# Will this change to a Trainium2 kernel pass its check?

The kernel runs 3 model parts in a row (internvit, dcn, santa) on the 8 cores of one Trainium2 chip. It is written with Tile and Bass and kept as a source tree under src/, which a build step joins into one file. The check builds it, runs it in the instruction-level simulator with the race detector on, and compares the outputs with a reference. The source before the change passes.

## The change

~~~diff
--- a/src/common/exchange.py
+++ b/src/common/exchange.py
@@ -1,41 +1,60 @@
+from collections import Counter
 from contextlib import contextmanager
 from concourse import mybir
 from concourse.replica_groups import get_cc_xor_peer_info, get_hbm_peer
 from src.common.types import CORES, GROUPS
 class Line:
     def __init__(self, tc, cc):
-        self.tc, self.cc, self.used = tc, cc, 0
+        self.tc, self.cc, self.used, self.sent, self.sources = tc, cc, 0, None, []
+        self.broadcasts, self.single = 0, Counter()
     def _sem(self):
         self.used += 1
         return self.cc.sems[self.used - 1]
+    def keep_count(self):
+        self.sent = self._sem()
+    def _broadcast(self, out, mine, **pattern):
+        sem = self._sem()
+        if self.sent:
+            self.broadcasts += self.tc.nc.gpsimd.remote_dma_broadcast_local_sem_inc
+            self.sources.append(mine)
+        return sem, self.cc.remote_dma_broadcast_einops(out, mine, remote_sem=sem, local_sem=self.sent, **pattern)
+    def _single(self, arm, to, out, mine, sem):
+        if self.sent:
+            self.single[arm] += bin(to["dma_engine_mask"]).count("1")
+        self.cc.remote_dma(out, mine, remote_sem=sem, local_sem=self.sent, **to)
     def gather(self, out, mine, pattern, **wait):
-        sem = self._sem()
-        inc = self.cc.remote_dma_broadcast_einops(out[:], mine[:], remote_sem=sem, repeat=pattern)
+        sem, inc = self._broadcast(out[:], mine[:], repeat=pattern)
         self.cc.wait_inc(sem, inc, acquire=[out[:]], **wait)
     def meet(self, flags, flag):
         self.gather(flags, flag, "R p c -> S p R c", block_collective=True)
     def swap(self, out, mine, pattern):
-        sem = self._sem()
-        inc = self.cc.remote_dma_broadcast_einops(out[:], mine[:], remote_sem=sem, rearrange=pattern)
+        sem, inc = self._broadcast(out[:], mine[:], rearrange=pattern)
         self.cc.wait_inc(sem, inc, acquire=[out[:]])
     def to_sibling(self, out, mine):
         sem = self._sem()
+        self.sources += [mine] if self.sent else []
         for arm in self.tc.SwitchCoreId([mybir.EngineType.Pool], n=128):
             peer = get_hbm_peer(arm.pa)
-            self.cc.remote_dma(out, mine, remote_sem=sem, pid=peer.peer_pid, routing_id=peer.peer_routing_id, dma_engine_mask=peer.peer_dma_mask)
+            to = dict(pid=peer.peer_pid, routing_id=peer.peer_routing_id, dma_engine_mask=peer.peer_dma_mask)
+            self._single(arm.logical, to, out, mine, sem)
         self.cc.wait_inc(sem, 16, acquire=[out])
     def to_first(self, *items):
         sem = self._sem()
+        self.sources += [mine for _, mine, _ in items] if self.sent else []
         route = lambda core, rank, node: get_cc_xor_peer_info(core, rank, node_id_4=node)
         total = sum(bin(route(r, r, 0).peer_dma_mask).count("1") for r in range(1, CORES))
         for arm in self.tc.SwitchCoreId([mybir.EngineType.Pool], n=128):
             rank = arm.logical % CORES
             if rank:
-                to = route(arm.logical, rank, arm.node_id_4)
+                peer = route(arm.logical, rank, arm.node_id_4)
+                to = dict(pid=peer.peer_pid, routing_id=peer.peer_routing_id, dma_engine_mask=peer.peer_dma_mask)
                 for slot, mine, _ in items:
-                    self.cc.remote_dma(slot(rank), mine, remote_sem=sem, pid=to.peer_pid, routing_id=to.peer_routing_id, dma_engine_mask=to.peer_dma_mask)
+                    self._single(arm.logical, to, slot(rank), mine, sem)
             else:
                 self.cc.wait_inc(sem, total * len(items), acquire=[every[:] for _, _, every in items])
+    def finish(self):
+        for arm in self.tc.SwitchCoreId([mybir.EngineType.Pool], n=128):
+            self.cc.wait_inc(self.sent, self.broadcasts + self.single[arm.logical], acquire_for_writing=self.sources, block_collective=True)
 class Exchange:
     def __init__(self, k):
         self.k = k
--- a/src/dcn/cross0.py
+++ b/src/dcn/cross0.py
@@ -56,7 +56,7 @@
     pp = k.arena.pp
     with k.flows.section("dcn_first") as f:
         const = weights.columns(k, f, d, pp[0][:, 0, :].bitcast(BF16))
-        f.finish(f.pe.tick(warm(k, pp[1][:, 0, :], 36)), k.c.ones, pp[1])
+        f.finish(f.pe.tick(warm(k, pp[1][:, 0, :], 60)), k.c.ones, pp[1])
         a = First(k, f, d, d.parts[0])
         a.cross(const)
         a.deep(const)
--- a/src/dcn/cross1.py
+++ b/src/dcn/cross1.py
@@ -23,32 +23,37 @@
         self.crossed = f.dve.tick(nc.vector.tensor_add(p.x2[:], p.x2[:], p.x1[:]))
         f.finish(self.crossed, p.x1, p.own, p.x2)
     def total(self, *free):
-        k, f, p, nc = self.k, self.f, self.p, self.k.nc
+        k, f, p = self.k, self.f, self.p
         f.pe.wait(*free)
-        s = f.pe.tick(accumulate(k, self.z2, ((k.c.ident[:], p.d2got[:, r, :]) for r in range(8))))
-        f.finish(s, p.d2got)
-        f.act.wait(s)
-        self.summed = f.act.tick(nc.scalar.activation(p.h2[:], self.z2, ACT.Relu, bias=k.tail.col(cfg.N + "b_d2", 0)))
+        self.shares = f.pe.tick(accumulate(k, self.z2, ((k.c.ident[:], p.d2got[:, r, :]) for r in range(8))))
+        f.finish(self.shares, p.d2got)
+    def hidden(self):
+        k, f, p = self.k, self.f, self.p
+        f.act.wait(self.shares)
+        self.summed = f.act.tick(k.nc.scalar.activation(p.h2[:], self.z2, ACT.Relu, bias=k.tail.col(cfg.N + "b_d2", 0)))
         f.finish(self.summed, p.h2)
     def turn(self, *free):
-        k, f, p, nc = self.k, self.f, self.p, self.k.nc
+        k, f, p = self.k, self.f, self.p
         f.pe.wait(self.crossed, *free)
         out = [self.turned[:, 256 * b + P * m : 256 * b + P * m + P] for b in range(p.blocks) for m in range(2)]
-        tm = self.rows = f.pe.tick(turn(k, out, [p.x2[:, m, p.block(b)] for b in range(p.blocks) for m in range(2)], exact=True))
-        f.finish(tm, p.x2)
-        sm = statistics(k, f, p.st[0 : p.rows], self.turned, p.blocks, tm)
+        self.rows = f.pe.tick(turn(k, out, [p.x2[:, m, p.block(b)] for b in range(p.blocks) for m in range(2)], exact=True))
+        f.finish(self.rows, p.x2)
+    def statistics(self):
+        k, f, p, nc = self.k, self.f, self.p, self.k.nc
+        sm = statistics(k, f, p.st[0 : p.rows], self.turned, p.blocks, self.rows)
         f.finish(sm, p.st)
-        f.act.wait(tm, sm)
+        f.act.wait(self.rows, sm)
         self.kept = f.act.tick(nc.scalar.copy(p.xp[0 : p.rows].rearrange("p b c -> p (b c)"), self.turned))
         f.finish(self.kept, p.xp)
+    def all(self):
+        for step in (self.cross, self.total, self.hidden, self.turn, self.statistics):
+            step()
 def run_a(k, d, m):
     pp = k.arena.pp
     with k.flows.section("dcn_second_a") as f:
         k.nc.scalar.preload_act_table_set(LOG_EXP)
         a = Second(k, f, d, d.parts[0], pp[2][:, 0, :], pp[2][:, 1, :], pp[2][:, 0, :])
-        a.cross()
-        a.total()
-        a.turn()
+        a.all()
         out, _ = share(k, f, d.parts[1])
         out, shared = share(k, f, d.parts[2], *out)
         done = down(k, f, m, pp[3], None, range(8))
@@ -67,24 +72,12 @@
         f.finish(done, m.hid, k.stream.slot("down2"), k.stream.slot("down3"))
         share_b(k, f, m, pp[3], done)
         f.finish(turn_own(k, f, m.y0A, m.y0rA, pp[0][:, 0, :]), pp[0])
-class PartB:
-    def __init__(self, k, f, d, banks):
-        self.d, self.b = d, Second(k, f, d, d.parts[1], *banks)
-    def product(self):
-        self.b.cross()
-    def rest(self):
-        self.b.total()
-        self.b.turn(self.b.read)
-        self.b.f.finish(self.b.crossed, self.d.cols2)
-        return self.b.summed, self.b.kept
 def run_c(k, d):
     pp = k.arena.pp
     with k.flows.section("dcn_second_c") as f:
         k.nc.scalar.preload_act_table_set(LOG_EXP)
         c = Second(k, f, d, d.parts[2], pp[1][:, 0, :], pp[1][:, 1, :], pp[1][:, 0, :])
-        c.cross()
-        c.total()
-        c.turn()
+        c.all()
         f.finish(c.read, d.cols2)
         f.finish(c.summed, pp[1], d.cols2)
         f.finish(c.kept, pp[1])
--- a/src/santa/mlp.py
+++ b/src/santa/mlp.py
@@ -1,20 +1,23 @@
 import concourse.bass as bass
-from src.dcn.cross1 import PartB
+from src.dcn.cross1 import Second
 from src.dcn.rows import turn_own
 from src.santa.down import down
 from src.santa.up import Norm, spread, up
 def run_up(k, s, d, vm):
     pp, nc = k.arena.pp, k.nc
     with k.flows.section("santa_up") as f:
-        part, turned = PartB(k, f, d, [pp[3][:, 0, :], pp[3][:, 1, :], pp[3][:, 0, :]]), []
-        rows = spread(k, f, s, pp[2], part.product)
+        b, turned = Second(k, f, d, d.parts[1], pp[3][:, 0, :], pp[3][:, 1, :], pp[3][:, 0, :]), []
+        rows = spread(k, f, s, pp[2], b.cross)
         k.stream.issue(f, "sd3", rows)
         norm = Norm(k, f, s, rows, pp[2])
         banks = [pp[i // 2][:, i % 2, :].rearrange("p (m q) -> p m q", m=2) for i in range(4)]
-        own = lambda: turned.append(turn_own(k, f, vm.y0B, vm.y0rB, pp[3][:, 1, :], *marks))
-        marks = []
-        between = {2: [lambda: marks.extend(part.rest())], 5: [own]}
-        hid = up(k, f, s, norm, banks, between)
+        b.total()
+        b.turn(b.read)
+        def behind():
+            b.hidden()
+            b.statistics()
+            turned.append(turn_own(k, f, vm.y0B, vm.y0rB, pp[3][:, 1, :], b.summed))
+        hid = up(k, f, s, norm, banks, behind)
         f.sp.wait(norm.h[4])
         f.dve.wait(*turned)
         for half, y0r in (("A", vm.y0rA), ("B", vm.y0rB)):
@@ -24,8 +27,9 @@
         for i in range(2):
             m = f.dve.tick(nc.vector.tensor_copy(s.res[:, i : i + 1, :], blocks[:, bass.ds(k.pid + 8 * i, 1), :]))
         f.finish(m, s.res, s.yall)
-        for mark in (*marks, *turned):
+        for mark in (b.kept, *turned):
             f.finish(mark, pp[3])
+        f.finish(b.crossed, k.tail.cols)
         f.finish(norm.last, pp[2], s.mv, s.st3all)
         f.finish(norm.h[15], s.tt, s.rs, k.c.eps5)
         f.finish(hid[-1], pp[0], pp[1], s.hid, k.tail.cols)
--- a/src/santa/up.py
+++ b/src/santa/up.py
@@ -25,7 +25,7 @@
         m = self.last = f.dve.tick(nc.vector.tensor_tensor(t, t, self.rows[:, 1, 0:192], ALU.mult))
         f.act.wait(m)
         self.h[j] = f.act.tick(nc.scalar.activation(s.h[:, j, :], t, ACT.Identity, bias=k.tail.col(cfg.N + "b_m", j), scale=k.tail.col(cfg.N + "g_m", j)))
-def up(k, f, s, norm, banks, between):
+def up(k, f, s, norm, banks, behind):
     nc = k.nc
     w = [k.stream.view(f"su{j}") for j in range(4)]
     def mul(m, j):
@@ -35,10 +35,9 @@
         f.pe.wait(norm.h[j])
         for m in range(8):
             mul(m, j)
-        for work in between.get(j, ()):
-            work()
     for j in range(12, 16):
         norm.block(j)
+    behind()
     k.stream.ready(f.pe, "su3")
     out = []
     for bank in range(4):
--- a/src/schedule.py
+++ b/src/schedule.py
@@ -14,7 +14,7 @@
     pp, tiles = k.arena.pp, arrivals(v, m, d, s)
     att = Attend(k, v, (pp[0], pp[3]), [pp[2][:, i, :] for i in range(2)], [pp[1][:, i, :] for i in range(2)])
     ln1.padding(k, v)
-    with k.x.line(len(tiles), [t[:] for t in tiles]) as line:
+    with k.x.line(len(tiles) + 1, [t[:] for t in tiles]) as line:
         internvit(k, line, v, m, d, s, att)
         dcn(k, line, m, d, s)
         tokens(k, line, m, d, s)
@@ -55,6 +55,7 @@
     line.gather(s.st3all[0 : a.rows], d.st3[0 : a.rows], "R p b c -> S p R b c")
     line.gather(s.yall, d.y1T, "R p m t -> S p R m t")
     cross1.last_product(k, m)
+    line.keep_count()
     line.to_sibling(m.gB[:], m.sB[:])
     line.to_first(rows(s, a), own_rows(s, m, "A"))
     vmlp.total_b(k, m)
@@ -85,12 +86,12 @@
     finish.run_bc(k, d, s)
     for p in (c, b):
         line.to_first(rows(s, p))
-    store(k, s, "1C")
+    for p in "CB":
+        store(k, s, "1" + p)
     for i in range(2):
         reduce(k, s, i)
         y2 = ((s.every2a[i], P, s.y2a[i]), (s.every2b[i], 64, s.y2b[i]))
         line.to_first(*((lambda r, e=every, n=n: e[0:n, r], y[0:n], every) for every, n, y in y2))
         store(k, s, f"2.{i}")
-        if i == 0:
-            store(k, s, "1B")
+    line.finish()
 
~~~

## Review

The change adds a local count of sent remote transfers, a final wait on it, moves the Store of 1B, and reorders the second DCN part inside santa_up. Which order of transfers and stores does src/schedule.py set up to line 80?

~~~text
$ cat -n src/schedule.py | sed -n '1,80p'
1	import concourse.bass as bass
2	from src.common.types import P
3	from src.dcn import cross0, cross1, finish, weights
4	from src.internvit import enter, half_b, ln1
5	from src.internvit import mlp as vmlp
6	from src.internvit.attend import Attend
7	from src.outputs import store
8	from src.santa import config as santa
9	from src.santa import mlp as smlp
10	from src.santa.down import reduce
11	from src.setup import arrivals, setup
12	def run(k):
13	    v, m, d, s = setup(k)
14	    pp, tiles = k.arena.pp, arrivals(v, m, d, s)
15	    att = Attend(k, v, (pp[0], pp[3]), [pp[2][:, i, :] for i in range(2)], [pp[1][:, i, :] for i in range(2)])
16	    ln1.padding(k, v)
17	    with k.x.line(len(tiles), [t[:] for t in tiles]) as line:
18	        internvit(k, line, v, m, d, s, att)
19	        dcn(k, line, m, d, s)
20	        tokens(k, line, m, d, s)
21	def internvit(k, line, v, m, d, s, att):
22	    ln1.statistics(k, v)
23	    line.gather(v.srall[0 : ln1.ROWS], v.sr[0 : ln1.ROWS], "R p c -> S p R c")
24	    enter.run(k, v, att)
25	    enter.to_owners(line, v.mixa, v.gotA)
26	    half_b.run(k, v, m, att)
27	    enter.to_owners(line, v.mixb, v.gotB)
28	    line.to_sibling(m.hA[:, 1], m.hA[:, 0])
29	    vmlp.first(k, v, m, lambda f: weights.fold(k, f))
30	    line.to_sibling(m.hB[:, 1], m.hB[:, 0])
31	    line.to_sibling(m.gA[:], m.sA[:])
32	    vmlp.second_up(k, m, lambda f: small_loads(k, f, d, s))
33	    vmlp.total_a(k, m)
34	    for p in d.parts:
35	        line.gather(p.yT, getattr(m, "y0A" + p.name), "R p j q -> S p R j q")
36	    vmlp.used_up(k, d.flag)
37	    line.meet(d.flags, d.flag)
38	def dcn(k, line, m, d, s):
39	    a, b, c = d.parts
40	    x1 = lambda p: line.gather(p.x1all, p.x1h, "R p m c -> S p R m c")
41	    d2 = lambda p: line.swap(p.d2got, p.d2p, "R p s c -> s p R c")
42	    st = lambda p: line.gather(p.stall[0 : p.rows], p.st[0 : p.rows], "R p b c -> S p R b c")
43	    h2 = lambda p: line.gather(p.h2all, p.h2, "R p c -> S p R c")
44	    cross0.run(k, d)
45	    for send in (x1, d2):
46	        send(a)
47	    for p in (b, c):
48	        x1(p)
49	    cross1.run_a(k, d, m)
50	    for send in (h2, st):
51	        send(a)
52	    for p in (b, c):
53	        d2(p)
54	    finish.run_a(k, d, s)
55	    line.gather(s.st3all[0 : a.rows], d.st3[0 : a.rows], "R p b c -> S p R b c")
56	    line.gather(s.yall, d.y1T, "R p m t -> S p R m t")
57	    cross1.last_product(k, m)
58	    line.to_sibling(m.gB[:], m.sB[:])
59	    line.to_first(rows(s, a), own_rows(s, m, "A"))
60	    vmlp.total_b(k, m)
61	def small_loads(k, f, d, s):
62	    b_down = k.ins[santa.N + "b_down"]
63	    own = [(s.bd[:, P * i : P * i + P], b_down[bass.ds(k.spid * P + 1024 * i, P)]) for i in range(2)]
64	    f.finish(weights.load_rows(k, f, d, *own), s.bd)
65	def rows(s, p):
66	    every = s.every1[p.name]
67	    return lambda r: every[0 : p.rows, r], p.y1[0 : p.rows], every
68	def own_rows(s, m, half):
69	    every = s.every0[half]
70	    return lambda r: every[:, r], getattr(m, "y0r" + half)[:], every
71	def tokens(k, line, m, d, s):
72	    a, b, c = d.parts
73	    smlp.run_up(k, s, d, m)
74	    line.to_first(own_rows(s, m, "B"))
75	    for what in ("1A", "0A", "0B"):
76	        store(k, s, what)
77	    line.gather(b.h2all, b.h2, "R p c -> S p R c")
78	    line.gather(b.stall[0 : b.rows], b.st[0 : b.rows], "R p b c -> S p R b c")
79	    cross1.run_c(k, d)
80	    line.gather(c.h2all, c.h2, "R p c -> S p R c")
~~~

Which engine steps do cross, total and turn hold, with which banks and waits?

~~~text
$ cat -n src/dcn/cross1.py | sed -n '1,80p'
1	from src.dcn import config as cfg
2	from src.dcn.cross0 import product, share
3	from src.dcn.rows import turn_own
4	from src.internvit.feed import down
5	from src.internvit.mlp import share_b
6	from src.common.norm import statistics
7	from src.common.pe import accumulate, turn
8	from src.common.types import ACT, ALU, LOG_EXP, P
9	class Second:
10	    def __init__(self, k, f, d, p, product_bank, sum_bank, rows_bank):
11	        self.k, self.f, self.d, self.p = k, f, d, p
12	        self.z1, self.z2, self.turned = p.two(product_bank), sum_bank[:, 0 : p.n], rows_bank[0 : p.rows, 0 : 256 * p.blocks]
13	    def cross(self, *free):
14	        k, f, p, nc = self.k, self.f, self.p, self.k.nc
15	        f.pe.wait(*free)
16	        z = product(k, f, self.z1, k.stream.view("c1"), lambda j: p.x1all[:, j // 2, j % 2, :], 16)
17	        f.finish(z, p.x1all, k.stream.slot("c1"))
18	        f.dve.wait(z)
19	        for m in range(2):
20	            t = f.dve.tick(nc.vector.scalar_tensor_tensor(p.x2[:, m, :], self.z1[:, m, :], k.tail.col(cfg.N + "b_c1", m), p.own[:, m, :], ALU.add, ALU.mult))
21	        f.dve.wait(t)
22	        self.read = t
23	        self.crossed = f.dve.tick(nc.vector.tensor_add(p.x2[:], p.x2[:], p.x1[:]))
24	        f.finish(self.crossed, p.x1, p.own, p.x2)
25	    def total(self, *free):
26	        k, f, p, nc = self.k, self.f, self.p, self.k.nc
27	        f.pe.wait(*free)
28	        s = f.pe.tick(accumulate(k, self.z2, ((k.c.ident[:], p.d2got[:, r, :]) for r in range(8))))
29	        f.finish(s, p.d2got)
30	        f.act.wait(s)
31	        self.summed = f.act.tick(nc.scalar.activation(p.h2[:], self.z2, ACT.Relu, bias=k.tail.col(cfg.N + "b_d2", 0)))
32	        f.finish(self.summed, p.h2)
33	    def turn(self, *free):
34	        k, f, p, nc = self.k, self.f, self.p, self.k.nc
35	        f.pe.wait(self.crossed, *free)
36	        out = [self.turned[:, 256 * b + P * m : 256 * b + P * m + P] for b in range(p.blocks) for m in range(2)]
37	        tm = self.rows = f.pe.tick(turn(k, out, [p.x2[:, m, p.block(b)] for b in range(p.blocks) for m in range(2)], exact=True))
38	        f.finish(tm, p.x2)
39	        sm = statistics(k, f, p.st[0 : p.rows], self.turned, p.blocks, tm)
40	        f.finish(sm, p.st)
41	        f.act.wait(tm, sm)
42	        self.kept = f.act.tick(nc.scalar.copy(p.xp[0 : p.rows].rearrange("p b c -> p (b c)"), self.turned))
43	        f.finish(self.kept, p.xp)
44	def run_a(k, d, m):
45	    pp = k.arena.pp
46	    with k.flows.section("dcn_second_a") as f:
47	        k.nc.scalar.preload_act_table_set(LOG_EXP)
48	        a = Second(k, f, d, d.parts[0], pp[2][:, 0, :], pp[2][:, 1, :], pp[2][:, 0, :])
49	        a.cross()
50	        a.total()
51	        a.turn()
52	        out, _ = share(k, f, d.parts[1])
53	        out, shared = share(k, f, d.parts[2], *out)
54	        done = down(k, f, m, pp[3], None, range(8))
55	        f.finish(done, m.hid, pp[3], k.stream.slot("down0"), k.stream.slot("down1"))
56	        for o in out[2:]:
57	            f.finish(o, pp[0], pp[1])
58	        f.finish(a.read, d.cols2)
59	        f.finish(a.summed, pp[2], d.cols2)
60	        f.finish(a.kept, pp[2])
61	        f.finish(a.rows, k.c.identf)
62	        f.finish(shared, k.stream.slot("d23"), k.c.ident)
63	def last_product(k, m):
64	    pp = k.arena.pp
65	    with k.flows.section("vit_last") as f:
66	        done = down(k, f, m, pp[3], None, range(8, 16))
67	        f.finish(done, m.hid, k.stream.slot("down2"), k.stream.slot("down3"))
68	        share_b(k, f, m, pp[3], done)
69	        f.finish(turn_own(k, f, m.y0A, m.y0rA, pp[0][:, 0, :]), pp[0])
70	class PartB:
71	    def __init__(self, k, f, d, banks):
72	        self.d, self.b = d, Second(k, f, d, d.parts[1], *banks)
73	    def product(self):
74	        self.b.cross()
75	    def rest(self):
76	        self.b.total()
77	        self.b.turn(self.b.read)
78	        self.b.f.finish(self.b.crossed, self.d.cols2)
79	        return self.b.summed, self.b.kept
80	def run_c(k, d):
~~~

What does run_up finish, and on which marks does pp[3] end?

~~~text
$ cat -n src/santa/mlp.py | sed -n '1,60p'
1	import concourse.bass as bass
2	from src.dcn.cross1 import PartB
3	from src.dcn.rows import turn_own
4	from src.santa.down import down
5	from src.santa.up import Norm, spread, up
6	def run_up(k, s, d, vm):
7	    pp, nc = k.arena.pp, k.nc
8	    with k.flows.section("santa_up") as f:
9	        part, turned = PartB(k, f, d, [pp[3][:, 0, :], pp[3][:, 1, :], pp[3][:, 0, :]]), []
10	        rows = spread(k, f, s, pp[2], part.product)
11	        k.stream.issue(f, "sd3", rows)
12	        norm = Norm(k, f, s, rows, pp[2])
13	        banks = [pp[i // 2][:, i % 2, :].rearrange("p (m q) -> p m q", m=2) for i in range(4)]
14	        own = lambda: turned.append(turn_own(k, f, vm.y0B, vm.y0rB, pp[3][:, 1, :], *marks))
15	        marks = []
16	        between = {2: [lambda: marks.extend(part.rest())], 5: [own]}
17	        hid = up(k, f, s, norm, banks, between)
18	        f.sp.wait(norm.h[4])
19	        f.dve.wait(*turned)
20	        for half, y0r in (("A", vm.y0rA), ("B", vm.y0rB)):
21	            m = f.dve.tick(nc.vector.tensor_copy(s.every0[half][:, 0], y0r[:]))
22	            f.finish(m, s.every0[half], y0r)
23	        blocks = s.yall[:].rearrange("p r m t -> p (r m) t")
24	        for i in range(2):
25	            m = f.dve.tick(nc.vector.tensor_copy(s.res[:, i : i + 1, :], blocks[:, bass.ds(k.pid + 8 * i, 1), :]))
26	        f.finish(m, s.res, s.yall)
27	        for mark in (*marks, *turned):
28	            f.finish(mark, pp[3])
29	        f.finish(norm.last, pp[2], s.mv, s.st3all)
30	        f.finish(norm.h[15], s.tt, s.rs, k.c.eps5)
31	        f.finish(hid[-1], pp[0], pp[1], s.hid, k.tail.cols)
32	        f.end(s.h, k.c.identf, k.c.ident, *(k.stream.slot(f"su{j}") for j in range(4)), lanes=("pe",))
33	def run_down(k, s):
34	    pp = k.arena.pp
35	    with k.flows.section("santa_down") as f:
36	        banks = [pp[2 + i // 2][:, i % 2, :] for i in range(4)]
37	        z, last = down(k, f, s, banks)
38	        for m in last:
39	            f.finish(m, pp[2], pp[3])
40	        f.finish(z, s.hid, *(k.stream.slot(f"sd{j}") for j in range(4)))
~~~

The diff shows that the PE steps of part B's total and turn now stand before the blocks, and that turn_own waits for summed but no longer for kept. Hazards to check: a wait lost in front of pp[3] bank 1, an early overwrite of an open send's source, a count that the last wait cannot reach, and a shared address of a later tile. Which files does src hold in all?

~~~text
$ wc -l src/*
    1 src/NAME
  206 src/build.py
   35 src/common/arena.py
   37 src/common/consts.py
   45 src/common/exchange.py
   49 src/common/flow.py
   17 src/common/kernel.py
   30 src/common/norm.py
   30 src/common/params.py
   18 src/common/pe.py
   29 src/common/stream.py
    9 src/common/types.py
    7 src/dcn/config.py
   75 src/dcn/cross0.py
   91 src/dcn/cross1.py
   58 src/dcn/finish.py
   12 src/dcn/parts.py
   41 src/dcn/plan.py
   13 src/dcn/rows.py
   21 src/dcn/weights.py
  103 src/internvit/attend.py
   17 src/internvit/config.py
   69 src/internvit/enter.py
   31 src/internvit/feed.py
   41 src/internvit/half_b.py
   99 src/internvit/ln1.py
   92 src/internvit/mlp.py
   53 src/internvit/norm2.py
   66 src/internvit/plan.py
   74 src/internvit/qkv.py
   23 src/main.py
   24 src/outputs.py
    8 src/santa/config.py
   35 src/santa/down.py
   40 src/santa/mlp.py
   29 src/santa/plan.py
   52 src/santa/up.py
   95 src/schedule.py
   35 src/setup.py
 1810 total
~~~

The DCN plan holds the offsets of the sources p.h2, p.st and p.y1. At which offsets do they lie, and who shares them?

~~~text
$ cat -n src/dcn/plan.py | sed -n '1,41p'
1	from src.common.types import BF16, F32
2	PER = {"A": 24, "B": 24, "C": 16}
3	def parts(name, shape, dtype, *at):
4	    return {name + p: (shape(per, per // 16 + per // 24), dtype, a) for (p, per), a in zip(PER.items(), at, strict=True)}
5	PLACES = {
6	    **parts("yT", lambda n, b: [8, 8, n], BF16, 0, 3072, 6144),
7	    **parts("own", lambda n, b: [2, 8 * n], BF16, 55296, 56064, 56832),
8	    **parts("x1", lambda n, b: [2, 8 * n], F32, 57344, 63488, 62464),
9	    **parts("x1h", lambda n, b: [2, 8 * n], BF16, 65536, 66304, 67072),
10	    **parts("h1", lambda n, b: [2, 8 * n], BF16, 67584, 68352, 44544),
11	    "flag": ([1], F32, 69120),
12	    "gn": ([256], BF16, 69632),
13	    "bn": ([256], BF16, 70144),
14	    "bd3": ([256], BF16, 70656),
15	    "pk2": ([128], BF16, 72192),
16	    "cols2": ([47], F32, 72448),
17	    "flags": ([8, 1], F32, 76256),
18	    **parts("stall", lambda n, b: [8, b, 6], F32, 76512, 76896, 73152),
19	    "st3": ([2, 6], F32, 77280),
20	    **parts("st", lambda n, b: [b, 6], F32, 77376, 77440, 77344),
21	    **parts("mv", lambda n, b: [b, 2], F32, 77504, 77536, 77632),
22	    **parts("rs", lambda n, b: [b], F32, 77568, 77600, 77792),
23	    "bc0": ([2], F32, 77728),
24	    **parts("h2all", lambda n, b: [8, 8 * n], BF16, 79872, 82944, 86016),
25	}
26	OVER_UP = {
27	    **parts("x1all", lambda n, b: [8, 2, 8 * n], BF16, 0, 6144, 12288),
28	    **parts("d2got", lambda n, b: [8, 8 * n], BF16, 16384, 19456, 22528),
29	    **parts("d2p", lambda n, b: [8, 8 * n], BF16, 24576, 27648, 30720),
30	}
31	OVER_C0 = {
32	    **parts("x2", lambda n, b: [2, 8 * n], F32, 0, 1536, 3072),
33	    "xpA": ([2, 256], F32, 4096),
34	    "xpB": ([2, 256], F32, 6144),
35	}
36	LATER = {
37	    **parts("y1", lambda n, b: [b, 256], BF16, 40960, 41984, 43008),
38	    **parts("h2", lambda n, b: [8 * n], BF16, 43520, 43904, 44288),
39	    "xpC": ([1, 256], F32, 63488),
40	    "y1T": ([2, 192], BF16, 49152),
41	}
~~~

The Santa plan holds y2a, y2b, part0, part1 and the gathered tiles. At which offsets do they lie against the DCN sources?

~~~text
$ cat -n src/santa/plan.py | sed -n '1,29p'
1	from src.common.types import BF16, F32
2	PLACES = {
3	    "part0": ([8, 192], BF16, 51200),
4	    "part1": ([8, 192], BF16, 54272),
5	    "y2a0": ([128], BF16, 57344),
6	    "y2a1": ([128], BF16, 57600),
7	    "y2b0": ([128], BF16, 57856),
8	    "y2b1": ([128], BF16, 58112),
9	    "bd": ([256], BF16, 72640),
10	}
11	OVER_Y = {"every0A": ([8, 512], BF16, 0)}
12	OVER_UP = {
13	    "yall": ([8, 2, 192], BF16, 0),
14	    "every1B": ([8, 2, 256], BF16, 6144),
15	    "st3all": ([8, 2, 6], F32, 16384),
16	    "mv": ([2, 2], F32, 16768),
17	    "rs": ([2], F32, 16800),
18	    "every1C": ([8, 1, 256], BF16, 16896),
19	    "tt": ([4, 192], F32, 24576),
20	    "hid": ([8, 192], BF16, 27648),
21	    "res": ([2, 192], BF16, 30720),
22	}
23	OVER_SLOTS = {
24	    6: {"got0": ([8, 192], BF16, 0), "got1": ([8, 192], BF16, 3072)},
25	    7: {"every0B": ([8, 512], BF16, 0)},
26	    8: {"h": ([16, 192], BF16, 0)},
27	    11: {"every1A": ([8, 2, 256], BF16, 0)},
28	    12: {f"every2{h}{i}": ([8, 128], BF16, 2048 * (2 * "ab".index(h) + i)) for h in "ab" for i in range(2)},
29	}
~~~

The vision plan holds the sources sB, y0rA and y0rB. Where do they, gB and the vision tiles of the second half lie?

~~~text
$ cat -n src/internvit/plan.py | sed -n '1,66p'
1	from src.common.types import BF16, F32
2	ENTER = {
3	    "xnT": ([8, 1024], BF16, 0),
4	    **{f"xs{i}": ([2, 1024], BF16, 16384 + 4096 * i) for i in range(4)},
5	    "rsb": ([2, 512], F32, 32768),
6	    "xl": ([1024], BF16, 36864),
7	    "pT": ([4, 512], BF16, 81920),
8	    "rc": ([512], F32, 86016),
9	    "wraw": ([3, 8, 128], BF16, 38912),
10	    "ws": ([3, 8, 128], BF16, 45056),
11	    "qa": ([2, 1024], BF16, 51200),
12	    "ka": ([2, 1024], BF16, 55296),
13	    "va": ([2, 8, 128], BF16, 59392),
14	    "srall": ([8, 128], BF16, 63488),
15	    "mixa": ([512], BF16, 63488),
16	    "mixb": ([512], BF16, 64512),
17	    "gotA": ([8, 64], BF16, 65536),
18	    "gotB": ([8, 64], BF16, 66560),
19	    "xo": ([1024], BF16, 67584),
20	    "xb": ([8, 128], F32, 69632),
21	    "lift": ([384], BF16, 69632),
22	    "head": ([384], BF16, 70400),
23	    "tail": ([384], F32, 71168),
24	    "sr": ([128], BF16, 72704),
25	    "bsel": ([8, 9], BF16, 72960),
26	    "rscol": ([8], F32, 73120),
27	    "lnv": ([1], F32, 73152),
28	    "t9": ([3, 3], BF16, 73184),
29	    "pk1": ([128], BF16, 73984),
30	    "gain": ([8], F32, 74496),
31	    "gb": ([2, 8], BF16, 74592),
32	    "cols1": ([64], F32, 74656),
33	    "cols1b": ([64], BF16, 74912),
34	    "brow": ([3, 128], BF16, 75168),
35	    "st6": ([2, 6], F32, 76000),
36	    "mr": ([3], F32, 76064),
37	    "mneg": ([2, 4, 72], BF16, 76512),
38	}
39	MLP = {
40	    "hA": ([2, 8, 64], BF16, 79872),
41	    "xhA": ([8, 64], BF16, 49152),
42	    "xhB": ([8, 64], BF16, 82944),
43	    "sqA": ([8, 64], BF16, 50176),
44	    "sqB": ([8, 64], BF16, 84992),
45	    "rsA": ([64], F32, 73728),
46	    "rsB": ([64], F32, 86272),
47	    "x2A": ([8, 64], F32, 40960),
48	    "cA": ([8, 64], F32, 43008),
49	    "x2B": ([8, 64], F32, 45056),
50	    "cB": ([8, 64], F32, 47104),
51	    "sA": ([8, 64], BF16, 49152),
52	    "sB": ([8, 64], BF16, 50176),
53	    "hid": ([16, 128], BF16, 51200),
54	    "y0AA": ([8, 24], BF16, 59392),
55	    "y0AB": ([8, 24], BF16, 59776),
56	    "y0AC": ([8, 16], BF16, 60160),
57	    "y0A": ([8, 64], BF16, 60416),
58	    "y0rA": ([512], BF16, 59392),
59	    "y0B": ([8, 64], BF16, 60416),
60	    "y0rB": ([512], BF16, 61440),
61	    "hB": ([2, 8, 64], BF16, 67584),
62	    "ob": ([8], F32, 77664),
63	    "db": ([8], F32, 77696),
64	    "gA": ([8, 64], BF16, 77824),
65	    "gB": ([8, 64], BF16, 78848),
66	}
~~~

At the byte offsets in the plans, the counted sources sB 50176 to 51200, y0rA 59392 to 60416, y0rB 61440 to 62464 and h2B from 43904 do not touch part0 at 51200. Where in the libraries is the einops broadcast defined, with the class of the collective context and the constant for its local increment?

~~~text
$ grep -rnE 'def remote_dma_broadcast_einops|def remote_dma\b|remote_dma_broadcast_local_sem_inc|class TileCollectiveContext|block_collective|def collective\(' lib/concourse
(library or docs, not printed)
~~~

A new hazard is open: to_sibling and to_first send inside arms. The grep placed the collective context in tile.py from line 603. What does it demand of a counted send and of the last wait?

~~~text
$ cat -n lib/concourse/tile.py | sed -n '603,682p'
(library or docs, not printed)
~~~

Lines 636 to 664 of tile.py say that Tile does not track the completion of a send that has a local_sem, that a broadcast counts the constant and a point-to-point send 1 for each engine that its masks name between them, and that tc.SwitchCoreId adds no ring reset unless a tc.If inside an arm sends. Sources of the sibling send are open. Does total_b of src/internvit/mlp.py write sB's bytes 50176 to 51200?

~~~text
$ cat -n src/internvit/mlp.py | sed -n '50,92p'
50	def used_up(k, flag):
51	    with k.flows.section("vit_used_up") as f:
52	        f.finish(f.pool.tick(k.nc.gpsimd.memset(flag[:], 1.0)), flag)
53	def share_a(k, f, m, pair, done, carried):
54	    nc = k.nc
55	    out = pair[:].rearrange("p b (m q) -> p (b m) q", m=4)
56	    ls = wide(k.late.block(cfg.N + "ls_m", cfg.KB), cfg.OWN)
57	    c, x2, s = m.cA, m.x2A, m.sA
58	    f.dve.wait(done, carried)
59	    f.finish(f.dve.tick(nc.vector.tensor_mul(s[:], out[:, :, 64:128], ls)), s)
60	    t = f.dve.tick(nc.vector.tensor_mul(c[:], out[:, :, 0:64], ls))
61	    f.dve.wait(t)
62	    o = f.dve.tick(nc.vector.tensor_add(c[:], c[:], x2[:]))
63	    f.finish(o, c, x2, pair, k.late.cols)
64	def share_b(k, f, m, pair, done):
65	    nc, dve, act = k.nc, [], []
66	    for bank in (0, 1):
67	        mine, his = slice(4 * bank, 4 * bank + 4), range(4 - 4 * bank, 8 - 4 * bank)
68	        out = [pair[:, i, :].rearrange("p (m q) -> p m q", m=4) for i in (bank, 1 - bank)]
69	        f.dve.wait(done, *act)
70	        ls = wide(k.late.block(cfg.N + "ls_m", cfg.KB)[:, mine], cfg.OWN)
71	        dve.append(f.dve.tick(nc.vector.tensor_mul(m.cB[:, mine, :], out[0][:, :, 0:64], ls)))
72	        f.act.wait(done, *dve[:bank])
73	        for i, j in enumerate(his):
74	            ins = nc.scalar.activation(m.sB[:, j, :], out[1][:, i, 64:128], ACT.Identity, scale=k.late.col(cfg.N + "ls_m", j))
75	        act.append(f.act.tick(ins))
76	    f.finish(dve[1], m.cB, pair, k.late.cols)
77	    f.finish(act[1], m.sB, pair, k.late.cols)
78	def total_a(k, m):
79	    with k.flows.section("vit_total_A") as f:
80	        for p, q in PARTS.items():
81	            y = getattr(m, "y0A" + p)
82	            ins = f.dve.tick(k.nc.vector.tensor_tensor(y[:], m.cA[:, :, q], m.gA[:, :, q], ALU.add))
83	            f.finish(ins, y)
84	        ins = f.dve.tick(k.nc.vector.tensor_tensor(m.y0A[:], m.cA[:], m.gA[:], ALU.add))
85	        f.finish(ins, m.y0A, m.cA, m.gA)
86	def total_b(k, m):
87	    add = k.nc.gpsimd.tensor_tensor
88	    with k.flows.section("vit_total_B") as f:
89	        t = f.pool.tick(add(m.cB[:], m.cB[:], m.x2B[:], ALU.add))
90	        f.finish(t, m.x2B)
91	        f.pool.wait(t)
92	        f.finish(f.pool.tick(add(m.y0B[:], m.cB[:], m.gB[:], ALU.add)), m.cB, m.gB, m.y0B)
~~~

total_b writes cB and y0B and not sB. Which tiles do run_a and run_bc of src/dcn/finish.py write, and where do they write p.y1?

~~~text
$ cat -n src/dcn/finish.py | sed -n '1,58p'
1	from src.common.norm import aggregate, inverse_root
2	from src.common.pe import accumulate, blocks, turn
3	from src.common.types import ALU, BF16, P
4	def normalize(k, f, d, p):
5	    nc, r = k.nc, slice(0, p.rows)
6	    xp, mv, rs = p.xp[r], p.mv[r], p.rs[r]
7	    m = aggregate(k, f, [mv[:, b, :] for b in range(p.blocks)], [p.stall[r, :, b, :] for b in range(p.blocks)])
8	    root = inverse_root(k, f, rs, mv[:, :, 1], k.c.eps5[r], m)
9	    f.dve.wait(m)
10	    for b in range(p.blocks):
11	        ins = nc.vector.scalar_tensor_tensor(xp[:, b, :], xp[:, b, :], mv[:, b, 0:1], d.gn[r], ALU.subtract, ALU.mult)
12	    return f.dve.tick(ins), root
13	def deep(k, f, d, p, b, bank, ready, *free):
14	    w3, out, r = k.stream.view("d23", 1), bank[0 : p.rows, 0:256], slice(0, p.rows)
15	    f.pe.wait(*free)
16	    biases = [(k.c.ident[:, r], t[:]) for t in (d.bn, d.bd3)]
17	    z = f.pe.tick(accumulate(k, out, biases + [(p.h2all[:, j, p.block(b)], w3[:, j, :]) for j in range(8)]))
18	    f.dve.wait(z, *ready)
19	    return f.dve.tick(k.nc.vector.scalar_tensor_tensor(p.y1[r, b, :], p.xp[r, b, :], p.rs[r, b : b + 1], out, ALU.mult, ALU.add)), z
20	def keep(k, f, p, every, made):
21	    f.dve.wait(made)
22	    m = f.dve.tick(k.nc.vector.tensor_copy(every[0 : p.rows, 0], p.y1[0 : p.rows]))
23	    f.finish(m, every, p.y1)
24	def rows(k, f, d, p, banks, every):
25	    ready = normalize(k, f, d, p)
26	    for b in range(p.blocks):
27	        m, z = deep(k, f, d, p, b, banks[b], ready)
28	    f.finish(m, p.xp, p.stall, p.mv, p.rs, d.gn, p.y1)
29	    f.finish(z, p.h2all, d.bn, d.bd3, k.c.ident, k.stream.slot("d23"))
30	    keep(k, f, p, every, m)
31	    return m
32	def run_a(k, d, s):
33	    nc, pp, p = k.nc, k.arena.pp, d.parts[0]
34	    with k.flows.section("dcn_tokens") as f:
35	        bank = [pp[0][:, i, 0:P].bitcast(BF16).rearrange("p (m q) -> p m q", m=2) for i in range(2)]
36	        ready = normalize(k, f, d, p)
37	        made = [deep(k, f, d, p, b, pp[2][:, b, :], ready) for b in range(2)]
38	        for b, (m, z) in enumerate(made):
39	            f.pe.wait(m)
40	            t = f.pe.tick(turn(k, [bank[b][:, i, 0:96] for i in range(2)], blocks(p.y1[0:96, b, :], 2)))
41	            f.dve.wait(m)
42	            sm = f.dve.tick(nc.vector.bn_stats(d.st3[0:96, b, :], p.y1[0:96, b, :]))
43	            f.act.wait(t)
44	            ym = f.act.tick(nc.scalar.copy(d.y1T[:, :, p.block(b)], bank[b][:, :, 0:96]))
45	        f.finish(sm, d.st3)
46	        f.finish(ym, d.y1T, pp[0])
47	        f.finish(m, pp[2], p.xp, p.stall, p.mv, p.rs, d.gn, k.c.eps5)
48	        f.finish(sm, p.y1)
49	        f.finish(t, p.y1, k.c.ident)
50	        f.finish(z, p.h2all, d.bn, d.bd3, k.stream.slot("d23"))
51	        keep(k, f, p, s.every1["A"], m)
52	def run_bc(k, d, s):
53	    pp = k.arena.pp
54	    with k.flows.section("dcn_rows") as f:
55	        c = rows(k, f, d, d.parts[2], [pp[3][:, 0, :]], s.every1["C"])
56	        b = rows(k, f, d, d.parts[1], [pp[2][:, i, :] for i in range(2)], s.every1["B"])
57	        f.finish(b, pp[2])
58	        f.finish(c, pp[3], k.c.eps5)
~~~

src/dcn/finish.py writes y1 of a part before its send. Still open is turn_own behind summed alone. Which PSUM bytes and engines does turn_own use?

~~~text
$ cat -n src/dcn/rows.py | sed -n '1,13p'
1	from src.common.types import BF16, P
2	def turn_own(k, f, y, rows, bank, *free):
3	    nc, out = k.nc, bank.bitcast(BF16)
4	    f.pe.wait(*free)
5	    for j in range(8):
6	        h, c = j // 4, j % 4 * P
7	        ins = nc.tensor.transpose(out[64 * h : 64 * h + 64, c : c + P], y[:, j, :], k.c.ident[:])
8	    t = f.pe.tick(ins)
9	    f.finish(t, y, k.c.ident)
10	    f.act.wait(t)
11	    m = f.act.tick(nc.scalar.copy(rows[:], out[:, 0:512]))
12	    f.finish(m, rows)
13	    return m
~~~

The last listing showed turn_own using PE and ACT in the bank that it is handed, which in run_up is pp[3] bank 1. The capacity for a 37th collective slot, src/santa/down.py and the fit of the last wait in the schedule were not read. Does the changed kernel pass?

## Verdict

1. The change counts later sends on one local slot, waits once at the end, moves the PE steps of part B's total and turn ahead of the blocks and its Relu, statistics and copy behind them, and moves Store 1B; part B's cross stays in spread.
2. Sends before keep_count get no local slot, as before; for the sends after it the completion is left to the count that finish waits for.
3. Plan offsets keep sB 50176-51200, y0rA 59392-60416, y0rB 61440-62464, y1 40960-43520, h2 43520-44544 and part0/part1 51200-57344 apart.
4. The writers read (share_b, turn_own, Second, run_a, run_bc) write their counted sources before the sends, and total_b writes none; reduce was not read and is likely the same.
5. Count: tile.py 644-650 gives one constant per broadcast, one per mask engine per single send, as the change sums.
6. Ring reset: tile.py 657-664 exempts SwitchCoreId where no tc.If inside an arm sends, as here, and finish executes its wait in the arm of every core.
7. pp[3]: turn waits b.read and crossed; hidden waits shares; turn_own overwrites bank 1 after summed; statistics and the copy read bank 0.
8. PE's wait on summed needs the Relu, which waits on PE's earlier mark shares and follows earlier ACT work; none of it depends on later PE work, so no cycle.
9. The heaviest risk, an overwritten open source, found no writer: passes.

Forecast: passes.

## The check

~~~text
tile_stack_internvit_dcn_santa.py: 37 modules, 1658 lines
Relative error of output 0 in the simulator: 2.665e-03
Relative error of output 1 in the simulator: 4.486e-03
Relative error of output 2 in the simulator: 5.110e-03
1 passed
~~~

## What the pass rests on

The check answered that the changed kernel passes, with relative errors up to 5.110e-03. The diff and the listings showed that ACT reads pp[3] bank 1 in hidden after the blocks and that turn_own's PE transposes overwrite it. Is the mark b.summed what holds the two apart?

The mark b.summed in behind makes PE wait until ACT's Relu in hidden has read z2 from pp[3] bank 1, before turn_own transposes y0B into the same bank. PE's other waits up to there reach norm.h[11] at most, and hidden stands after norm.h[15] on ACT, so nothing else orders the read and the overwrite. Without it the transposes of PE race with the read of ACT on pp[3], and the kernel should fail with a race.

~~~diff
--- a/src/santa/mlp.py
+++ b/src/santa/mlp.py
@@ -16,7 +16,7 @@
         def behind():
             b.hidden()
             b.statistics()
-            turned.append(turn_own(k, f, vm.y0B, vm.y0rB, pp[3][:, 1, :], b.summed))
+            turned.append(turn_own(k, f, vm.y0B, vm.y0rB, pp[3][:, 1, :]))
         hid = up(k, f, s, norm, banks, behind)
         f.sp.wait(norm.h[4])
         f.dve.wait(*turned)
~~~

Data race: the race detector likely reports RaceCondition on pp[3] in santa_up, between turn_own's PE transposes and ACT's Relu read of bank 1 in hidden.

~~~text
tile_stack_internvit_dcn_santa.py: 37 modules, 1658 lines
E   concourse.bass_interp.WorkerRaceCondition: Worker process crashed during simulation: 1 (exit code 1), 2 (exit code 1), 3 (exit code 1), 4 (exit code 1), 5 (exit code 1), 6 (exit code 1), 7 (exit code 1), 8 (exit code 1)
E   Worker 1 raised bass_rust.PsumBankConflict: PSUM bank conflict (core 0): Activation READ(pp3) and the earlier PE WRITE(pp3) both use PSUM bank 7, partitions 0-31, and nothing orders them: the earlier instruction is PE instruction #1562 and engine Activation is only synchronized with PE instructions through #1458. Two engines may not access one 2048-byte PSUM bank within the same 32-partition quadrant at the same time, reads included and whether or not their bytes overlap (here partitions 0-63 on PE and 0-127 on Activation): the bank is one single-ported RAM per partition and the hardware does not arbitrate. On trn2 the NEFF runs to completion and NRT reports TRAINIUM_NC_ERROR_TYPE_PSUM_COLLISION (NRT_EXEC_COMPLETED_WITH_ERR, code 1004), a colliding read can return corrupted data and a colliding Activation or DVE write is mostly dropped; measured for every pairing of a PE write, an Activation read or write and a DVE read or write in one block, clean across quadrants and across banks. Order the two with a semaphore wait, or put them on different banks. (neuron-cc's scheduler fences
E   Prior Instruction I-3563 :  PE Matmult out=[dt.bfloat16@pp3_set+1408:[[2048, 64], [1, 128]]] in=[dt.bfloat16@timed_kernel/const_ident_116_set:[[128, 128], [1, 128]], dt.bfloat16@timed_kernel/mlp_y0B_206_set+192:[[512, 128], [1, 64]]] start_tensor_calc=True stop_tensor_calc=True is_transpose=True tile_size=(128, 64) tile_position=(0, 0)  layer=timed_kernel
E   Current Instruction I-3553 : ACT Activation wait:S[act0]>=45 out=[dt.bfloat16@timed_kernel/dcn2_h2B_263_set:[[192, 128], [1, 192]]] in=[dt.float32@pp3_set+512:[[1024, 128], [1, 192]], dt.float32@timed_kernel/dcn_cols2_233_set+6:[[47, 128], [1, 1]], 1, 0] func=ActivationFunctionType.Relu  update:S[act2]++1 layer=timed_kernel
E   Prior WRITE AP: PhysicalAccessPattern(ap=[[2048, 64], [1, 128]], offset=1408, dtype=dt.bfloat16, dynamic_ap_info=None, memref='pp3', memsetref='pp3_set', shape_register=None, bass_ap=None)
E   Current READ AP: PhysicalAccessPattern(ap=[[1024, 128], [1, 192]], offset=512, dtype=dt.float32, dynamic_ap_info=None, memref='pp3', memsetref='pp3_set', shape_register=None, bass_ap=None)
E   Prior Instruction Traceback:
E     File "test_sim_stack_internvit_dcn_santa.py", line 1161, in test_tile_stack_internvit_dcn_santa
E       _rtest()
E     File "test_sim_stack_internvit_dcn_santa.py", line 867, in test_tile_stack_internvit_dcn_santa
E       _ret = tile_stack_internvit_dcn_santa_kernel(tc, ins, outs)
E     File "src/main.py:23, in tile_stack_internvit_dcn_santa_kernel
E       schedule__run(k)
E     File "src/schedule.py:20, in schedule__run
E       schedule__tokens(k, line, m, d, s)
E     File "src/schedule.py:74, in schedule__tokens
E       santa_mlp__run_up(k, s, d, m)
E     File "src/santa/mlp.py:20, in santa_mlp__run_up
E       hid = santa_up__up(k, f, s, norm, banks, behind)
E     File "src/santa/up.py:40, in santa_up__up
E       behind()
E     File "src/santa/mlp.py:19, in behind
E       turned.append(dcn_rows__turn_own(k, f, vm.y0B, vm.y0rB, pp[3][:, 1, :]))
E     File "src/dcn/rows.py:7, in dcn_rows__turn_own
E       ins = nc.tensor.transpose(out[64 * h : 64 * h + 64, c : c + common_types__P], y[:, j, :], k.c.ident[:])
E   Current Instruction Traceback:
E     File "test_sim_stack_internvit_dcn_santa.py", line 1161, in test_tile_stack_internvit_dcn_santa
E       _rtest()
E     File "test_sim_stack_internvit_dcn_santa.py", line 867, in test_tile_stack_internvit_dcn_santa
E       _ret = tile_stack_internvit_dcn_santa_kernel(tc, ins, outs)
E     File "src/main.py:23, in tile_stack_internvit_dcn_santa_kernel
E       schedule__run(k)
E     File "src/schedule.py:20, in schedule__run
E       schedule__tokens(k, line, m, d, s)
E     File "src/schedule.py:74, in schedule__tokens
E       santa_mlp__run_up(k, s, d, m)
E     File "src/santa/mlp.py:20, in santa_mlp__run_up
E       hid = santa_up__up(k, f, s, norm, banks, behind)
E     File "src/santa/up.py:40, in santa_up__up
E       behind()
...
E       b.hidden()
E     File "src/dcn/cross1.py:33, in hidden
E       self.summed = f.act.tick(k.nc.scalar.activation(p.h2[:], self.z2, common_types__ACT.Relu, bias=k.tail.col(dcn_config__N + "b_d2", 0)))
E   (The other workers' errors are in this exception's `raised`, and on stderr.)
1 failed
~~~

## Why

In the changed src/santa/mlp.py, turn_own receives b.summed, so PE transposes y0B into pp[3][:, 1, :] after ACT's Relu in hidden has read z2 from that bank. The changed kernel passed; with that mark taken away, worker 1 raised PsumBankConflict between Activation READ(pp3) and the earlier PE WRITE(pp3) in PSUM bank 7, and the message says that nothing orders them. The runs do not isolate the count that line.finish waits for, the moved store of 1B, the longer warm or the rest of the new order in santa_up.

To carry away: the source before the change and the version that passed both gave turn_own the mark of the Relu that reads pp[3] bank 1, and the version without that mark failed on that bank.

Read before the verdict: src/schedule.py:1-80, src/dcn/cross1.py:1-80, src/santa/mlp.py:1-60, src/dcn/plan.py:1-41, src/santa/plan.py:1-29, src/internvit/plan.py:1-66, lib/concourse/tile.py:603-682, src/internvit/mlp.py:50-92, src/dcn/finish.py:1-58, src/dcn/rows.py:1-13.
